# Will this change to a Trainium2 kernel pass its check?

The kernel runs 3 model parts in a row (opt, t5dec, granited) on the 8 cores of one Trainium2 chip. It is written with Tile and Bass and kept as a source tree under src/, which a build step joins into one file. The check builds it, runs it in the instruction-level simulator with the race detector on, and compares the outputs with a reference. The source before the change passes.

## The change

~~~diff
--- a/src/common/vectors.py
+++ b/src/common/vectors.py
@@ -1,10 +1,10 @@
 from src.common.consts import boot, const
 from src.common.kit import BF16, F32, G, J, P
 class ByFeature:
-    def __init__(self, kit, vectors):
-        self.kit, self.count = kit, {name: v.shape[0] for name, v in vectors.items()}
+    def __init__(self, kit, name, vectors, ring):
+        self.kit, self.name, self.count = kit, name, {name: v.shape[0] for name, v in vectors.items()}
         self.rows = J * sum(self.count.values())
-        self.raw = kit.arena.tile("row", [self.rows, 4 * P], BF16, 1)
+        self.raw = kit.arena.place(f"raw_{name}", kit.arena.plan[ring][0], [self.rows, 4 * P], BF16)
         at = 0
         for name, v in vectors.items():
             n = J * self.count[name]
@@ -16,7 +16,7 @@
         cols = self.raw[:].rearrange("n (p g) -> n g p", g=G)
         for g in range(G):
             kit.nc.tensor.transpose(ps[:, g * rows : (g + 1) * rows], cols[:, g, :], kit.ident[:rows, :rows])
-        out = const(kit, "v_features", [P, rows // J, J * G], F32)
+        out = const(kit, f"v_{self.name}", [P, rows // J, J * G], F32)
         kit.nc.vector.tensor_copy(out=out[:].rearrange("p n (j g) -> p (n j) g", g=G), in_=ps[:, : G * rows].rearrange("p (g n) -> p n g", g=G))
         at, parts = 0, {}
         for name, n in self.count.items():
--- a/src/opt/chain.py
+++ b/src/opt/chain.py
@@ -8,15 +8,17 @@
 from src.opt.config import CHUNKS, EPS, LAYERS, SCALE
 class Opt:
     def __init__(self, kit):
-        self.kit, self.xs, self.v, self.done, self.result = kit, None, None, Counter(), {}
+        self.kit, self.xs, self.v, self.done, self.result = kit, None, {}, Counter(), {}
         self.stage = Counter()
         self.hids = Permits(2)
     def own_tokens(self):
-        yield from self.kit.stream.need("optxown")
-        yield lambda: self.done[0, "projected"] > 0
+        yield from self.kit.stream.need("optown")
         self.xs = intake.own_tokens(self.kit)
     def take_vectors(self, v):
-        kit, self.v = self.kit, v
+        kit = self.kit
+        self.v |= v
+        if "b_q" not in v:
+            return
         b = const(kit, "o_bq8", [P, LAYERS, 2], F32)
         kit.nc.vector.tensor_scalar(out=b[:], in0=v["b_q"], scalar1=SCALE, scalar2=None, op0=ALU.mult)
         v["b_q"] = b
@@ -32,7 +34,6 @@
         return (yield from residual.share(self.kit, CHUNK, h, c))
     def added(self, c, l, step, bias, m, name):
         kit, tiles = self.kit, range(m.shape[1])
-        yield lambda: self.xs is not None
         new = residual.own(kit, CHUNK, 2 * c + step)
         residual.add_bias(kit, CHUNK, self.xs[c], self.v[bias][:, l, :], new)
         reads = [m, *kit.stream.tiles[name]]
@@ -42,10 +43,11 @@
     def chain(self, c):
         kit, s, done = self.kit, self.kit.stream, self.done
         for l in range(LAYERS):
-            if l:
+            if l or c:
+                yield lambda: self.xs is not None
                 h = yield from self.normed(c, l, "g_a", "b_a")
             else:
-                h = yield from intake.normed(kit, c, lambda: self.v and (self.v["g_a"][:, 0, :], self.v["b_a"][:, 0, :]))
+                h = yield from intake.normed(kit, lambda: (self.v["g_a"][:, 0, :], self.v["b_a"][:, 0, :]))
             yield lambda: l == 0 or done[l - 1, "attended"] == CHUNKS
             if c == 0:
                 self.cache = attention.Cache(kit)
--- a/src/opt/intake.py
+++ b/src/opt/intake.py
@@ -5,25 +5,19 @@
 from src.common.weave import Soon
 from src.opt.config import CHUNKS, EPS
 OWN = CHUNKS * CHUNK.n
-STAGED = [("row", 0), ("t_ck", 0), ("t_cv", 0)]
-def rows(kit, c):
-    ring, k = STAGED[c]
-    tile = kit.arena.place(f"x_rows{c}", kit.arena.plan[ring][k], [P, D], BF16)
-    src = kit.ins["opt_x"][c * P : (c + 1) * P, :]
-    kit.stream.fill(tile, [(tile[:, a : a + D // 2], src[:, a : a + D // 2]) for a in (0, D // 2)])
+WARM = 36
+def first_rows(kit):
+    tile = kit.arena.place("x_rows", kit.arena.plan["t_ck"][0], [P, D], BF16)
+    kit.stream.fill(tile, [(tile[:, a : a + D // 2], kit.ins["opt_x"][:P, a : a + D // 2]) for a in (0, D // 2)])
     return tile
 def own_rows(kit):
     raw = kit.arena.place("x_raw", kit.arena.plan["o_hid"][0], [OWN, D], BF16)
     x, pid = kit.ins["opt_x"], kit.nc.sync.partition_id()
     spans = [(0, FIRST, 0), (FIRST, CHUNK.n - FIRST, CORES * FIRST)] + [(c * CHUNK.n, CHUNK.n, c * P) for c in (1, 2)]
-    for at, own, first in spans:
-        kit.nc.sync.dma_start(out=raw[at : at + own, :], in_=x[bass.ds(pid * own + first, own), :])
+    kit.stream.fill(raw, [(raw[at : at + own, :], x[bass.ds(pid * own + first, own), :]) for at, own, first in spans])
     return raw
-def plan(kit, *names):
-    for n in names:
-        kit.stream.plan(f"optx{n}", 0, lambda n=n: own_rows(kit) if n == "own" else rows(kit, n))
 def own_tokens(kit):
-    raw, ps, out = kit.stream.get("optxown"), kit.arena.turn(), []
+    raw, ps, out = kit.stream.get("optown"), kit.arena.turn(), []
     for k, cols in enumerate(by_feature(raw[:])):
         kit.flip(ps[:, k * OWN : (k + 1) * OWN], cols)
     turned = ps[:, : 16 * OWN].rearrange("p (k c i) -> p c k i", c=CHUNKS, i=CHUNK.n)
@@ -32,20 +26,24 @@
         kit.nc.vector.tensor_copy(out=CHUNK.grid(x[:]), in_=turned[:, c])
         out.append(x)
     return out
-def normed(kit, c, gain_bias):
-    nc, out = kit.nc, kit.boxes.full(c)
-    yield from kit.stream.need(f"optx{c}")
-    x = kit.stream.get(f"optx{c}")
+def warm(kit):
+    acc = kit.arena.acc()
+    for n in range(WARM):
+        kit.nc.tensor.matmul(acc[:, :P], lhsT=kit.ident[:], rhs=kit.ident[:], start=True, stop=True)
+def normed(kit, gain_bias):
+    nc, out = kit.nc, kit.boxes.full(0)
+    yield from kit.stream.need("optx")
+    x = kit.stream.get("optx")
     norm.rows(kit, x[:], EPS)
     yield Soon(5.5)
-    yield lambda: gain_bias() is not None
+    warm(kit)
     gain, bias = gain_bias()
-    order, cols, slots = kit.ident if c else kit.order_0, by_feature(x[:]), CHUNK.slots(out)
+    cols, slots = by_feature(x[:]), CHUNK.slots(out)
     for first in range(0, len(cols), 4):
         acc, tiles = kit.arena.acc(), range(first, first + 4)
         parts = [acc[:, (k - first) * P : (k - first + 1) * P] for k in tiles]
         for k, part in zip(tiles, parts):
-            kit.mm(part, cols[k], order[:])
+            kit.mm(part, cols[k], kit.order_0[:])
         for k, part in zip(tiles, parts):
             g, b = gain[:, k : k + 1], bias[:, k : k + 1]
             if first % 8:
--- a/src/opt/weights.py
+++ b/src/opt/weights.py
@@ -1,17 +1,18 @@
 from src.common import vectors
 from src.common.kit import G, J, P
-def features(kit):
-    return {n: kit.ins["opt_" + n] for n in ("g_a", "b_a", "b_o", "g_m", "b_m", "b_down")}
+FIRST_VECTORS = ("g_a", "b_a")
+def features(kit, first):
+    return {n: kit.ins["opt_" + n] for n in (FIRST_VECTORS if first else ("b_o", "g_m", "b_m", "b_down"))}
 def biases(kit):
-    i = kit.ins
-    rows = [i["opt_" + n].rearrange("l (a p) -> (l a) p", p=P) for n in ("b_q", "b_k", "b_v")]
-    parts = [vectors.interleaved(kit, "b_up", i["opt_b_up"]), vectors.transposed(kit, "b_qkv", rows)]
-    yield [next(p) for p in parts]
-    up, cols = [next(p) for p in parts]
-    v = {"b_up": up}
-    for n, name in enumerate(("b_q", "b_k", "b_v")):
-        v[name] = cols[:, 4 * n : 4 * n + 4].rearrange("p (l a) -> p l a", a=2)
-    yield v
+    rows = [kit.ins["opt_" + n].rearrange("l (a p) -> (l a) p", p=P) for n in ("b_q", "b_k", "b_v")]
+    part = vectors.transposed(kit, "b_qkv", rows)
+    yield next(part)
+    cols = next(part)
+    yield {n: cols[:, 4 * a : 4 * a + 4].rearrange("p (l a) -> p l a", a=2) for a, n in enumerate(("b_q", "b_k", "b_v"))}
+def hidden_biases(kit):
+    part = vectors.interleaved(kit, "b_up", kit.ins["opt_b_up"])
+    yield next(part)
+    yield {"b_up": next(part)}
 def by_feature(w):
     return w.rearrange("(j p g) n -> p j (g n)", j=J, g=G)
 def square(kit, w):
--- a/src/schedule.py
+++ b/src/schedule.py
@@ -37,7 +37,7 @@
     def __init__(self, kit):
         self.kit = kit
         consts.identity(kit)
-        self.features = ByFeature(kit, opt_weights.features(kit) | t5_weights.features(kit))
+        self.features = ByFeature(kit, "first", opt_weights.features(kit, True), "x_out")
         self.biases = opt_weights.biases(kit)
         next(self.biases)
         consts.make(kit)
@@ -46,12 +46,10 @@
         self.loads()
     def loads(self):
         kit = self.kit
-        intake.plan(kit, 0)
-        opt_weights.plan_attention(kit, 0, "vk")
-        intake.plan(kit, "own", 1)
-        opt_weights.plan_attention(kit, 0, "q")
-        intake.plan(kit, 2)
-        opt_weights.plan_attention(kit, 0, "o")
+        kit.stream.plan("optx", 0, lambda: intake.first_rows(kit))
+        opt_weights.plan_attention(kit, 0, "v")
+        kit.stream.plan("optown", 0, lambda: intake.own_rows(kit))
+        opt_weights.plan_attention(kit, 0, "kqo")
         opt_weights.plan_up(kit, 0)
         kit.stream.plan("slower", 0, kit.stream.slower)
         t5_weights.plan_source_weights(kit)
@@ -73,13 +71,19 @@
         for c in (1, 2):
             w.add(lambda c=c: CHUNKS + self.opt.stage[c], self.opt.chain(c))
         w.add(LATE, self.turn_vectors())
-        w.add(LATE, self.opt.own_tokens())
+        w.add(CHUNKS - 1, self.opt.own_tokens())
         w.add(LATE, self.outputs())
         w.run()
     def turn_vectors(self):
-        self.vectors = self.features.turn()
-        yield
-        self.opt.take_vectors(self.vectors | next(self.biases))
+        kit = self.kit
+        yield 1.9
+        self.opt.take_vectors(self.features.turn() | next(self.biases))
+        features = ByFeature(kit, "features", opt_weights.features(kit, False) | t5_weights.features(kit), "x_out")
+        biases = opt_weights.hidden_biases(kit)
+        next(biases)
+        yield 12.0
+        self.vectors = features.turn()
+        self.opt.take_vectors(self.vectors | next(biases))
     def prepare(self):
         kit = self.kit
         yield lambda: self.opt.done[0, "projected"] == 3
~~~

## Review

The change places raw_first, raw_features and x_rows in rings by name, leaves x_raw in o_hid and issues the own-token load through kit.stream.fill. The diff does not show who else lies in those rings. Which lines of src/ name x_out, t_ck, o_hid, the tile row, or call place, and with which ring?

~~~text
$ grep -rnE 'x_out|t_ck|o_hid|"row"|\.place\(|def place|\.plan\[' src
src/schedule.py:32:        kit.rows, kit.scores = Permits(len(kit.arena.plan["row"])), Permits(2)
src/schedule.py:104:        kit.stream.extend(kit.arena.plan["w_rest"])
src/schedule.py:109:        self.kit.stream.extend(self.kit.arena.plan["w_attention"])
src/common/norm.py:24:    squares = arena.place("n_squares", arena.plan["n_sq"][0], [P, D], BF16)
src/common/arena.py:14:    def place(self, name, offset, shape, dtype):
src/common/arena.py:17:        offsets = self.plan[ring]
src/common/arena.py:20:        return self.place(f"{ring}{k}", offsets[k], shape, dtype)
src/common/mailbox.py:3:BOXES = [("box_rows", 4096, 3), ("box_full", 4096, 3), ("box_hidden", 2048, 1), ("box_out", 4096, 2)]
src/common/mailbox.py:10:        self.out_tiles = [tile("box_out", 2048) for _ in range(2)]
src/common/stream.py:8:        self.offsets = kit.arena.plan["w"]
src/common/stream.py:50:        self.tiles[self.name].append(self.kit.arena.place(f"w{k}", self.offsets[k], [P, SLOT], BF16))
src/common/consts.py:7:    units = arena.plan["const"]
src/common/consts.py:12:    return arena.place(name, units[at], shape, dtype)
src/common/vectors.py:7:        self.raw = kit.arena.tile("row", [self.rows, 4 * P], BF16, 1)
src/common/collect.py:3:    x16 = kit.arena.tile("x_out", [P, grp.width], BF16, k)
src/common/collect.py:10:    rows = arena.tile("row", [grp.n, 2048], BF16, slot)
src/common/residual.py:10:    y = arena.tile("row", [grp.total, 2048], BF16, k)
src/t5dec/plan.py:2:    ("t_ck", 4096, 1),
src/t5dec/memory.py:7:        self.k = kit.arena.tile("t_ck", [P, 2, CORES * P], BF16)
src/t5dec/memory.py:37:                mem = kit.arena.tile("row", [P, KT, P], BF16, slot)
src/layout.py:10:    ("row", 4 * KB, 2),
src/layout.py:11:    ("x_out", KB // 2, 4),
src/build.py:181:    def place(name):
src/opt/intake.py:8:STAGED = [("row", 0), ("t_ck", 0), ("t_cv", 0)]
src/opt/intake.py:11:    tile = kit.arena.place(f"x_rows{c}", kit.arena.plan[ring][k], [P, D], BF16)
src/opt/intake.py:16:    raw = kit.arena.place("x_raw", kit.arena.plan["o_hid"][0], [OWN, D], BF16)
src/opt/plan.py:11:    ("o_hid", 2048, 2),
src/opt/ffn.py:8:    hid = arena.tile("o_hid", [P, HT, P], BF16, slot)
~~~

Rings are set in src/layout.py:10-11, src/opt/plan.py:11 and src/t5dec/plan.py:2; x_out is 4 slots of KB // 2, and src/common/collect.py:3 takes slots of it too. The raw tiles of the diff are 4 * P BF16 columns. How does src/layout.py place x_out and its neighbours?

~~~text
$ cat -n src/layout.py | sed -n '1,60p'
1	from src.common.consts import CONSTS
2	from src.common.mailbox import BOXES
3	from src.common.stream import SLOT
4	from src.granited.plan import RINGS as GRANITED
5	from src.opt import plan as opt
6	from src.t5dec import plan as t5
7	LIMIT = 212_700
8	KB = 1024
9	SHARED = [
10	    ("row", 4 * KB, 2),
11	    ("x_out", KB // 2, 4),
12	    ("n_sq", KB, 2),
13	    ("n_t", KB, 2),
14	    ("n_stat", 128, 8),
15	    ("n_part", 128, 4),
16	    ("a_stat", 32, 16),
17	]
18	def stack(plan, base, rings):
19	    for name, size, slots in rings:
20	        assert name not in plan and size % 32 == 0, name
21	        plan[name] = [base + k * size for k in range(slots)]
22	        base += size * slots
23	    return base
24	def slots(base, end):
25	    return [base + 2 * SLOT * k for k in range((end - base) // (2 * SLOT))]
26	def plan():
27	    out = {}
28	    boxes = stack(out, 0, CONSTS)
29	    source = stack(out, boxes, BOXES)
30	    shared = stack(out, source, t5.EARLY)
31	    early = stack(out, shared, SHARED)
32	    later = stack(out, early, opt.RINGS)
33	    assert stack(out, out["a_prob"][0], t5.SCORED) <= later
34	    stack(out, later, [("boot", KB // 2, 9)])
35	    tail = stack(out, later, t5.RINGS)
36	    end = stack(out, tail, opt.TAIL)
37	    assert stack(out, tail, GRANITED) <= end
38	    out["w"] = slots(-(-end // 32) * 32, LIMIT)
39	    out["w_attention"] = slots(source, shared) + slots(early, later)
40	    out["w_rest"] = slots(out["w_attention"][-1] + 2 * SLOT, tail)
41	    return out
~~~

The grep showed src/schedule.py:32, 104 and 109 touching the stream and the row permits, and the diff reorders loads and turn_vectors in the same file. Which tasks run beside turn_vectors, and at which rank?

~~~text
$ cat -n src/schedule.py | sed -n '1,80p'
1	from contextlib import ExitStack
2	from concourse import mybir
3	from src.common import collect, consts
4	from src.common.arena import Arena
5	from src.common.exchange import Exchange
6	from src.common.groups import CHUNK, FIRST
7	from src.common.kit import CORES, TABLES, P, Kit
8	from src.common.mailbox import Mailboxes
9	from src.common.pipeline import Pipeline
10	from src.common.stream import Stream
11	from src.common.vectors import ByFeature
12	from src.common.weave import Permits, Weaver
13	from src.granited import weights as granite_weights
14	from src.granited.layer import Granite
15	from src.layout import plan
16	from src.opt import intake
17	from src.opt import weights as opt_weights
18	from src.opt.chain import Opt
19	from src.t5dec import weights as t5_weights
20	from src.t5dec.layer import Layer as T5
21	SENDS = 60
22	E = mybir.EngineType
23	BY_HAND = {E.PE, E.Activation, E.DVE, E.Pool}
24	LOADS, CRITICAL, CHUNKS, SOURCE, KEYS, LATE = 0, 1, 10, 15, 16, 20
25	def run(tc, ins, outs):
26	    kit = Kit(tc, ins, outs)
27	    with ExitStack() as stack:
28	        kit.arena = Arena(kit, stack, plan())
29	        kit.boxes = Mailboxes(kit)
30	        kit.exchange = Exchange(kit, stack, kit.boxes.all, SENDS)
31	        kit.weaver, kit.stream, kit.pipeline = Weaver(kit), Stream(kit), Pipeline(kit)
32	        kit.rows, kit.scores = Permits(len(kit.arena.plan["row"])), Permits(2)
33	        stack.enter_context(tc.manual_schedule(engines=BY_HAND))
34	        kit.nc.scalar.preload_act_table_set(TABLES)
35	        Program(kit).run()
36	class Program:
37	    def __init__(self, kit):
38	        self.kit = kit
39	        consts.identity(kit)
40	        self.features = ByFeature(kit, opt_weights.features(kit) | t5_weights.features(kit))
41	        self.biases = opt_weights.biases(kit)
42	        next(self.biases)
43	        consts.make(kit)
44	        consts.masks(kit)
45	        self.opt = Opt(kit)
46	        self.loads()
47	    def loads(self):
48	        kit = self.kit
49	        intake.plan(kit, 0)
50	        opt_weights.plan_attention(kit, 0, "vk")
51	        intake.plan(kit, "own", 1)
52	        opt_weights.plan_attention(kit, 0, "q")
53	        intake.plan(kit, 2)
54	        opt_weights.plan_attention(kit, 0, "o")
55	        opt_weights.plan_up(kit, 0)
56	        kit.stream.plan("slower", 0, kit.stream.slower)
57	        t5_weights.plan_source_weights(kit)
58	        t5_weights.plan_source(kit, 0)
59	        opt_weights.plan_down(kit, 0)
60	        opt_weights.plan_attention(kit, 1, "vkqo")
61	        t5_weights.plan_source(kit, 1)
62	        opt_weights.plan_up(kit, 1)
63	        opt_weights.plan_down(kit, 1)
64	        for q in (2, 3):
65	            t5_weights.plan_source(kit, q)
66	        t5_weights.plan_layer(kit)
67	        granite_weights.plan(kit)
68	    def run(self):
69	        kit, w = self.kit, self.kit.weaver
70	        w.add(LOADS, kit.stream.loader())
71	        w.add(CRITICAL, self.critical())
72	        w.add(SOURCE, self.prepare())
73	        for c in (1, 2):
74	            w.add(lambda c=c: CHUNKS + self.opt.stage[c], self.opt.chain(c))
75	        w.add(LATE, self.turn_vectors())
76	        w.add(LATE, self.opt.own_tokens())
77	        w.add(LATE, self.outputs())
78	        w.run()
79	    def turn_vectors(self):
80	        self.vectors = self.features.turn()
~~~

The lines show x_out as 4 slots of 512 bytes, so a raw tile of 4 * P BF16 columns (1024 bytes at P = 128) spans slots 0 and 1; before the change turn_vectors and own_tokens run at LATE, while how the weaver orders its tasks is still unseen. In src/opt/chain.py, named by the diff, which reads of self.v and self.xs still carry a wait?

~~~text
$ cat -n src/opt/chain.py | sed -n '8,87p'
8	from src.opt.config import CHUNKS, EPS, LAYERS, SCALE
9	class Opt:
10	    def __init__(self, kit):
11	        self.kit, self.xs, self.v, self.done, self.result = kit, None, None, Counter(), {}
12	        self.stage = Counter()
13	        self.hids = Permits(2)
14	    def own_tokens(self):
15	        yield from self.kit.stream.need("optxown")
16	        yield lambda: self.done[0, "projected"] > 0
17	        self.xs = intake.own_tokens(self.kit)
18	    def take_vectors(self, v):
19	        kit, self.v = self.kit, v
20	        b = const(kit, "o_bq8", [P, LAYERS, 2], F32)
21	        kit.nc.vector.tensor_scalar(out=b[:], in0=v["b_q"], scalar1=SCALE, scalar2=None, op0=ALU.mult)
22	        v["b_q"] = b
23	    def passed(self, l, *names):
24	        for n in names:
25	            self.done[l, n] += 1
26	            if self.done[l, n] == CHUNKS:
27	                self.kit.stream.free(f"opt{l}{n}")
28	    def normed(self, c, l, gain, bias):
29	        h = self.kit.arena.tile("h_own", [P, CHUNK.width], BF16, c)
30	        pair = lambda: (self.v[gain][:, l, :], self.v[bias][:, l, :])
31	        yield from norm.layer_norm(self.kit, CHUNK, self.xs[c][:], pair, EPS, h[:], c)
32	        return (yield from residual.share(self.kit, CHUNK, h, c))
33	    def added(self, c, l, step, bias, m, name):
34	        kit, tiles = self.kit, range(m.shape[1])
35	        yield lambda: self.xs is not None
36	        new = residual.own(kit, CHUNK, 2 * c + step)
37	        residual.add_bias(kit, CHUNK, self.xs[c], self.v[bias][:, l, :], new)
38	        reads = [m, *kit.stream.tiles[name]]
39	        rows = yield from residual.send_sums(kit, CHUNK, [m[:, a, :] for a in tiles], kit.stream.get(name), reads, c)
40	        self.stage[c] += 1
41	        self.xs[c] = residual.fold(kit, CHUNK, rows, new, new)
42	    def chain(self, c):
43	        kit, s, done = self.kit, self.kit.stream, self.done
44	        for l in range(LAYERS):
45	            if l:
46	                h = yield from self.normed(c, l, "g_a", "b_a")
47	            else:
48	                h = yield from intake.normed(kit, c, lambda: self.v and (self.v["g_a"][:, 0, :], self.v["b_a"][:, 0, :]))
49	            yield lambda: l == 0 or done[l - 1, "attended"] == CHUNKS
50	            if c == 0:
51	                self.cache = attention.Cache(kit)
52	            names = [f"opt{l}{n}" for n in "qkv"]
53	            yield from s.need(*names)
54	            bias = {n: self.v[n][:, l, :] for n in ("b_q", "b_k", "b_v")}
55	            q = yield from attention.project(kit, h, c, [s.get(n) for n in names], bias, self.cache)
56	            done[l, "projected"] += 1
57	            self.passed(l, *"qkv")
58	            yield lambda: done[l, "projected"] > c
59	            mix = yield from attention.mix(kit, q, c, self.cache)
60	            done[l, "attended"] += 1
61	            yield from s.need(f"opt{l}o")
62	            yield from self.added(c, l, 1, "b_o", mix, f"opt{l}o")
63	            self.passed(l, "o")
64	            h = yield from self.normed(c, l, "g_m", "b_m")
65	            yield from s.need(f"opt{l}up")
66	            yield self.hids.free
67	            slot = self.hids.take()
68	            hid = yield from ffn.hidden(kit, h, s.get(f"opt{l}up"), self.v["b_up"][:, l, :], slot)
69	            self.passed(l, "up")
70	            yield from s.need(f"opt{l}down")
71	            yield from self.added(c, l, 0, "b_down", hid, f"opt{l}down")
72	            self.hids.give(slot)
73	            self.passed(l, "down")
74	        self.result[c] = self.xs[c]
~~~

Chain.py:18-22 stored v itself in self.v, so v["b_q"] = b reached the readers at line 54; with self.v |= v that line writes another dictionary. Open hazards: the unscaled b_q, b_o and b_up read before the second turn, xs read before own_tokens, and overlap of raw tiles with x_out slots. Which lines use b_q, SCALE and bias?

~~~text
$ grep -rnE 'b_q|SCALE|bias\[|b_k|bias=' src/opt
src/opt/chain.py:8:from src.opt.config import CHUNKS, EPS, LAYERS, SCALE
src/opt/chain.py:21:        kit.nc.vector.tensor_scalar(out=b[:], in0=v["b_q"], scalar1=SCALE, scalar2=None, op0=ALU.mult)
src/opt/chain.py:22:        v["b_q"] = b
src/opt/chain.py:54:            bias = {n: self.v[n][:, l, :] for n in ("b_q", "b_k", "b_v")}
src/opt/intake.py:50:            g, b = gain[:, k : k + 1], bias[:, k : k + 1]
src/opt/intake.py:52:                nc.scalar.activation(out=slots[k], in_=CHUNK.tokens(part), func=ACT.Identity, scale=g, bias=b)
src/opt/config.py:4:SCALE = 0.125
src/opt/attention.py:5:from src.opt.config import COLS, SCALE
src/opt/attention.py:21:            b = bias["b_" + name][:, a : a + 1]
src/opt/attention.py:25:                out, scale = (q[:, a, :], SCALE) if name == "q" else (cache.k[:, a, c * P : (c + 1) * P], 1.0)
src/opt/attention.py:26:                nc.scalar.activation(out=out, in_=part, func=ACT.Identity, scale=scale, bias=b)
src/opt/weights.py:7:    rows = [i["opt_" + n].rearrange("l (a p) -> (l a) p", p=P) for n in ("b_q", "b_k", "b_v")]
src/opt/weights.py:8:    parts = [vectors.interleaved(kit, "b_up", i["opt_b_up"]), vectors.transposed(kit, "b_qkv", rows)]
src/opt/weights.py:12:    for n, name in enumerate(("b_q", "b_k", "b_v")):
src/opt/ffn.py:17:                nc.scalar.activation(out=hid[:, m, :], in_=out, func=ACT.Relu, bias=b_up[:, m : m + 1])
~~~

Attention.py:21-26 and SCALE = 0.125 at config.py:4 show q built with scale SCALE and bias b, so an unscaled b_q would not match the scaled sum; b's exact path needs lines 10-30. First the build-order hazards: what do a numeric yield such as 1.9 and 12.0, and Soon(5.5), mean to the weaver?

~~~text
$ grep -rnE . src/common/weave.py
1:class Soon(float):
2:    pass
3:class Task:
4:    def __init__(self, gen, rank):
5:        self.gen, self.rank, self.ready, self.cond, self.soon = gen, rank, 0.0, None, False
6:    def runnable(self):
7:        return self.cond is None or self.cond()
8:class Weaver:
9:    def __init__(self, kit):
10:        self.kit, self.now, self.tasks = kit, 0.0, []
11:    def add(self, rank, gen):
12:        task = Task(gen, rank if callable(rank) else lambda: rank)
13:        task.ready = self.now
14:        self.tasks.append(task)
15:    def pick(self):
16:        able = [t for t in self.tasks if t.runnable()]
17:        assert able, f"at {self.now:.0f} us every task waits for another"
18:        self.now = max(self.now, min(t.ready for t in able))
19:        return min((t for t in able if t.ready <= self.now), key=lambda t: (not t.soon, t.rank()))
20:    def run(self):
21:        while self.tasks:
22:            task = self.pick()
23:            before = self.kit.pe
24:            try:
25:                item = next(task.gen)
26:            except StopIteration:
27:                self.tasks.remove(task)
28:                item = None
29:            self.now += self.kit.pe - before
30:            task.soon = isinstance(item, Soon)
31:            task.cond, task.ready = (item, self.now) if callable(item) else (None, self.now + (item or 0.0))
32:class Permits:
33:    def __init__(self, n):
34:        self.open = list(range(n))
35:    def free(self):
36:        return bool(self.open)
37:    def take(self):
38:        return self.open.pop(0)
39:    def give(self, k):
40:        self.open.append(k)
~~~

Weave.py:19-31 answers it: a number sets ready to now plus that number, now advances by the growth of kit.pe during a step, Soon gives priority once ready, and a callable blocks until true. So whether take_vectors precedes the unguarded gain_bias() depends on when kit.stream.need("optx") opens. How do need, fill and loader in src/common/stream.py set that time, and what does a fill hand to Tile?

~~~text
$ cat -n src/common/stream.py | sed -n '1,80p'
1	import math
2	from src.common.kit import BF16, P
3	SLOT = 4096
4	PARTS = 4
5	class Stream:
6	    def __init__(self, kit):
7	        self.kit = kit
8	        self.offsets = kit.arena.plan["w"]
9	        self.open, self.held, self.views, self.tiles, self.due = list(range(len(self.offsets))), {}, {}, {}, {}
10	        self.lanes = [kit.tc.alloc_semaphore(f"lane{n}") for n in range(3)]
11	        self.loads, self.clock, self.queue = 0, 0.0, []
12	        self.run, self.pace = 512, 3.6
13	        self.stores, self.finished = [], False
14	    def plan(self, name, slots, load):
15	        self.queue.append((name, slots, load))
16	    def slower(self):
17	        self.lanes, self.run, self.pace = self.lanes[:2], 256, 4.8
18	    def loader(self):
19	        while self.queue:
20	            name, slots, load = self.queue.pop(0)
21	            if slots:
22	                yield lambda: len(self.open) >= slots
23	            self.name, self.tiles[name] = name, []
24	            self.views[name] = load()
25	            self.due[name] = self.clock
26	            yield
27	        self.finished = True
28	        for out, box in self.stores:
29	            self.kit.nc.sync.dma_start(out=out, in_=box)
30	    def store(self, out, box):
31	        if self.finished:
32	            self.kit.nc.sync.dma_start(out=out, in_=box)
33	        else:
34	            self.stores.append((out, box))
35	    def need(self, *names):
36	        yield lambda: all(n in self.views for n in names)
37	        yield max(0.0, max(self.due[n] for n in names) - self.kit.weaver.now)
38	    def get(self, name):
39	        return self.views[name]
40	    def free(self, *names):
41	        for n in names:
42	            self.open += self.held.pop(n)
43	            del self.views[n]
44	    def extend(self, offsets):
45	        self.open += range(len(self.offsets), len(self.offsets) + len(offsets))
46	        self.offsets = self.offsets + offsets
47	    def slot(self):
48	        k = self.open.pop(0)
49	        self.held.setdefault(self.name, []).append(k)
50	        self.tiles[self.name].append(self.kit.arena.place(f"w{k}", self.offsets[k], [P, SLOT], BF16))
51	        return self.tiles[self.name][-1]
52	    def fill(self, tile, moves):
53	        sync = self.kit.nc.sync
54	        lane = self.lanes[self.loads % len(self.lanes)]
55	        self.loads += 1
56	        size = sum(math.prod(src.shape) for _, src in moves) / (P * SLOT)
57	        self.clock = max(self.clock, self.kit.weaver.now) + self.pace * size
58	        with self.kit.tc.tile_critical(name=f"load{self.loads}", done={(lane, 16 * len(moves)): [tile]}):
59	            for out, src in moves:
60	                sync.dma_start(out=out, in_=src).then_inc(lane, 16)
61	    def flat(self, src):
62	        n, tile = src.shape[1], self.slot()
63	        ways = max(1, min(4, n // self.run))
64	        runs = [t.rearrange("p (r n) -> p r n", n=n if ways == 1 else self.run) for t in (tile[:, :n], src)]
65	        self.fill(tile, [[r[:, a::ways, :] for r in runs] for a in range(ways)])
66	        return tile[:, :n]
67	    def blocks(self, src):
68	        _, a, n = src.shape
69	        tile = self.slot()
70	        view = tile[:, : a * n].rearrange("p (a n) -> p a n", n=n)
71	        runs = [(at, min(at + self.run, n)) for at in range(0, n, self.run)]
72	        step = a if len(runs) > 1 else -(-a // PARTS)
73	        self.fill(tile, [[t[:, b : b + step, at:end] for t in (view, src)] for at, end in runs for b in range(0, a, step)])
74	        return view
~~~

Stream.py:35-37 and 56-58 give x_rows size 0.5 if D is 2048, so due is 3.6 * 0.5 = 1.8; Soon(5.5) then follows, likely later than 1.9. Lines 58-60 show Tile handed done = (lane, 16 * moves) for each filled tile. Back to the grep hits attention.py:21-26: how exactly is bias["b_q"] combined with the projection, and which path can bypass it?

~~~text
$ cat -n src/opt/attention.py | sed -n '1,60p'
1	from src.common.attend import attend
2	from src.common.groups import CHUNK
3	from src.common.kit import ACT, ALU, BF16, P
4	from src.common.project import feature_major
5	from src.opt.config import COLS, SCALE
6	class Cache:
7	    def __init__(self, kit):
8	        self.k = kit.arena.tile("o_k", [P, 2, 384], BF16)
9	        self.v = kit.arena.tile("o_v", [P, 3, COLS], BF16)
10	def project(kit, h, c, w, bias, cache):
11	    nc, arena = kit.nc, kit.arena
12	    slots = CHUNK.slots(h)
13	    q = arena.tile("q", [P, 2, P], BF16, c)
14	    vt = arena.tile("o_vt", [P, 2, P], BF16, c)
15	    for name, mat in zip("vkq", (w[2], w[1], w[0])):
16	        acc = arena.acc()
17	        parts = [acc[:, a * P : (a + 1) * P] for a in range(2)]
18	        for a, part in enumerate(parts):
19	            feature_major(kit, CHUNK.tokens(part), mat, a * P, slots)
20	        for a, part in enumerate(parts):
21	            b = bias["b_" + name][:, a : a + 1]
22	            if name == "v":
23	                nc.vector.tensor_scalar(out=vt[:, a, :], in0=part, scalar1=b, scalar2=None, op0=ALU.add)
24	            else:
25	                out, scale = (q[:, a, :], SCALE) if name == "q" else (cache.k[:, a, c * P : (c + 1) * P], 1.0)
26	                nc.scalar.activation(out=out, in_=part, func=ACT.Identity, scale=scale, bias=b)
27	        yield
28	    tp = arena.turn()
29	    for a in range(2):
30	        kit.flip(tp[:, a * P : (a + 1) * P], vt[:, a, :])
31	    kit.evac(cache.v[:, c, :], tp[:, :COLS])
32	    yield 0.5
33	    return q
34	def mix(kit, q, c, cache):
35	    out = kit.arena.tile("mix", [P, 2, P], BF16, c)
36	    value = lambda j, head: cache.v[:, j, 64 * head : 64 * head + 64]
37	    yield kit.scores.free
38	    permit = kit.scores.take()
39	    yield from attend(kit, permit, q, cache.k, value, c + 1, kit.causal if c else kit.causal_0, out)
40	    kit.scores.give(permit)
41	    return out
~~~

Attention.py:21-26 answers it: q leaves one activation with scale 0.125 on the sum and b added after, and no line between bypasses b, so b must already hold SCALE times b_q. Memory hazards stay open: raw_first and raw_features share x_out slots 0 and 1. What does place in src/common/arena.py hand the pool for a tile?

~~~text
$ cat -n src/common/arena.py | sed -n '1,50p'
1	from concourse import bass
2	from src.common.kit import BF16, F32, P
3	BANK = 2048
4	ACC, SCORE, TURN = (0, 1, 2), (3, 5), (7,)
5	class Arena:
6	    def __init__(self, kit, stack, plan):
7	        tc = kit.tc
8	        self.sbuf = stack.enter_context(tc.tile_pool(name="arena", bufs=1))
9	        self.psum = stack.enter_context(tc.tile_pool(name="banks", bufs=1, space=bass.MemoryType.PSUM))
10	        self.plan, self.count = plan, {}
11	    def next(self, ring, slots):
12	        n = self.count[ring] = self.count.get(ring, -1) + 1
13	        return n % slots
14	    def place(self, name, offset, shape, dtype):
15	        return self.sbuf.tile(list(shape), dtype, name=name, tag=name, offset=offset)
16	    def tile(self, ring, shape, dtype, k=None):
17	        offsets = self.plan[ring]
18	        if k is None:
19	            k = self.next(ring, len(offsets))
20	        return self.place(f"{ring}{k}", offsets[k], shape, dtype)
21	    def banks(self, kind, banks, shape, dtype, k=None):
22	        k = banks[self.next(kind, len(banks)) if k is None else k]
23	        return self.psum.tile(list(shape), dtype, name=f"{kind}{k}", tag=f"{kind}{k}", offset=k * BANK)
24	    def acc(self):
25	        return self.banks("acc", ACC, [P, 512], F32)
26	    def score(self, k):
27	        return self.banks("sc", SCORE, [P, 2, 512], F32, k)
28	    def turn(self):
29	        return self.banks("tp", TURN, [P, 1024], BF16)
~~~

Arena.py:14-20 shows that place hands the pool a tag, a name and a fixed offset; those lines do not show how equal bytes are ordered, so x_out reuse stays open. The second open item is const space, for v_first, v_features and o_bq8 among others. In src/common/consts.py, how do const and boot allocate?

~~~text
$ cat -n src/common/consts.py | sed -n '1,60p'
1	from src.common.groups import CHUNK, FIRST
2	from src.common.kit import ALU, BF16, CORES, D, F32, P, X
3	MASKED = -1.0e30
4	CONSTS = [("const", 32, 280)]
5	def const(kit, name, shape, dtype):
6	    arena = kit.arena
7	    units = arena.plan["const"]
8	    need = -(-shape[-1] * (shape[1] if len(shape) == 3 else 1) * (4 if dtype == F32 else 2) // 32)
9	    at = arena.count.get("const", 0)
10	    assert at + need <= len(units), name
11	    arena.count["const"] = at + need
12	    return arena.place(name, units[at], shape, dtype)
13	def boot(kit, width=P, dtype=F32, rows=P):
14	    return kit.arena.tile("boot", [rows, width], dtype)
15	def identity(kit):
16	    nc = kit.nc
17	    ones = kit.ones = boot(kit)
18	    nc.vector.memset(ones[:], 1.0)
19	    kit.ident32 = const(kit, "c_ident", [P, P], F32)
20	    nc.gpsimd.affine_select(out=kit.ident32[:], in_=ones[:], pattern=[[-1, P]], base=0, channel_multiplier=1, compare_op=ALU.is_equal, fill=0.0)
21	    kit.ident = const(kit, "c_ident16", [P, P], BF16)
22	    nc.vector.tensor_copy(out=kit.ident[:], in_=kit.ident32[:])
23	def make(kit):
24	    nc, ones = kit.nc, kit.ones
25	    kit.mean = const(kit, "c_mean", [P, P], F32)
26	    nc.vector.tensor_scalar(out=kit.mean[:], in0=ones[:], scalar1=1.0 / D, scalar2=None, op0=ALU.mult)
27	    kit.eps = {}
28	    for e in (1e-5, 1e-6):
29	        kit.eps[e] = const(kit, f"c_eps{e}", [P, 1], F32)
30	        nc.vector.memset(kit.eps[e][:], e)
31	    kit.pick = pick(kit, CHUNK)
32	def pick(kit, grp):
33	    wide = boot(kit, grp.n)
34	    kit.nc.vector.tensor_reduce(out=wide[:], in_=kit.ident32[:].rearrange("p (r i) -> p i r", r=CORES), axis=X, op=ALU.add)
35	    out = const(kit, "c_pick", [P, grp.n], BF16)
36	    kit.nc.vector.tensor_copy(out=out[:], in_=wide[:])
37	    return out
38	def halves(kit, src, name):
39	    out = []
40	    for first in (0, 64):
41	        t = const(kit, f"{name}{first}", [P, P], BF16)
42	        for half in (0, 64):
43	            eng = kit.nc.vector if first == half else kit.nc.gpsimd
44	            eng.tensor_copy(out=t[half : half + 64, :], in_=src[first : first + 64, :])
45	        out.append(t)
46	    return out
47	def masks(kit):
48	    nc = kit.nc
49	    zeros, plain = boot(kit), boot(kit)
50	    nc.gpsimd.memset(zeros[:], 0.0)
51	    nc.gpsimd.affine_select(out=plain[:], in_=zeros[:], pattern=[[-1, P]], base=0, channel_multiplier=1, compare_op=ALU.is_ge, fill=MASKED)
52	    kit.half = halves(kit, kit.ident32, "c_half")
53	    kit.causal = halves(kit, plain, "c_causal")
54	    token, mixed, own = boot(kit), boot(kit), boot(kit, 1)
55	    grid = token[:].rearrange("p (r i) -> p r i", r=CORES)
56	    nc.gpsimd.iota(grid[:, :, :FIRST], pattern=[[FIRST, CORES], [1, FIRST]], base=0, channel_multiplier=0, allow_small_or_imprecise_dtypes=True)
57	    nc.gpsimd.iota(grid[:, :, FIRST:], pattern=[[CHUNK.n - FIRST, CORES], [1, CHUNK.n - FIRST]], base=CORES * FIRST, channel_multiplier=0, allow_small_or_imprecise_dtypes=True)
58	    nc.gpsimd.iota(own[:], pattern=[[0, 1]], base=0, channel_multiplier=1, allow_small_or_imprecise_dtypes=True)
59	    kit.order_0 = const(kit, "c_order_0", [P, P], BF16)
60	    nc.vector.tensor_scalar(out=kit.order_0[:], in0=token[:], scalar1=own[:], scalar2=None, op0=ALU.is_equal)
~~~

Consts.py:4-14, with arena.py:11-20, show const as a bump allocator of 32-byte units with 280 in all, and boot as a round-robin over its slots with no release call; space for one extra rounding stays likely but unsummed. In src/common/vectors.py, what do interleaved and transposed allocate and read, now that hidden_biases runs in turn_vectors, and how do raw's fills and transposes pair?

~~~text
$ cat -n src/common/vectors.py | sed -n '1,60p'
1	from src.common.consts import boot, const
2	from src.common.kit import BF16, F32, G, J, P
3	class ByFeature:
4	    def __init__(self, kit, vectors):
5	        self.kit, self.count = kit, {name: v.shape[0] for name, v in vectors.items()}
6	        self.rows = J * sum(self.count.values())
7	        self.raw = kit.arena.tile("row", [self.rows, 4 * P], BF16, 1)
8	        at = 0
9	        for name, v in vectors.items():
10	            n = J * self.count[name]
11	            kit.nc.scalar.dma_start(out=self.raw[at : at + n, :], in_=v.rearrange("n (j f) -> (n j) f", j=J))
12	            at += n
13	    def turn(self):
14	        kit, rows = self.kit, self.rows
15	        ps = kit.arena.turn()
16	        cols = self.raw[:].rearrange("n (p g) -> n g p", g=G)
17	        for g in range(G):
18	            kit.nc.tensor.transpose(ps[:, g * rows : (g + 1) * rows], cols[:, g, :], kit.ident[:rows, :rows])
19	        out = const(kit, "v_features", [P, rows // J, J * G], F32)
20	        kit.nc.vector.tensor_copy(out=out[:].rearrange("p n (j g) -> p (n j) g", g=G), in_=ps[:, : G * rows].rearrange("p (g n) -> p n g", g=G))
21	        at, parts = 0, {}
22	        for name, n in self.count.items():
23	            parts[name] = out[:, at : at + n, :]
24	            at += n
25	        return parts
26	def interleaved(kit, name, src):
27	    n, width = src.shape
28	    m = width // P
29	    raw = boot(kit, n * m, BF16)
30	    view = raw[:].rearrange("p (n m) -> p n m", m=m)
31	    kit.nc.scalar.dma_start(out=view, in_=src.rearrange("n (p m) -> p n m", p=P))
32	    yield
33	    out = const(kit, f"v_{name}", [P, n, m], F32)
34	    kit.nc.vector.tensor_copy(out=out[:], in_=view)
35	    yield out
36	def transposed(kit, name, rows):
37	    total, at = sum(r.shape[0] for r in rows), 0
38	    raw = boot(kit, P, BF16)
39	    for r in rows:
40	        kit.nc.scalar.dma_start(out=raw[at : at + r.shape[0], :], in_=r)
41	        at += r.shape[0]
42	    yield
43	    ps = kit.arena.turn()
44	    kit.nc.tensor.transpose(ps[:, :total], raw[:total, :], kit.ident[:total, :total])
45	    out = const(kit, f"v_{name}", [P, total], F32)
46	    kit.nc.vector.tensor_copy(out=out[:], in_=ps[:, :total])
47	    yield out
~~~

Vectors.py:13-47 answer it: interleaved takes a boot tile and loads it on the scalar queue, turn transposes raw and copies it to const; later x_out use remains unread. For the b_q and x_out hazards: does any other line of src/ write or rescale self.v["b_q"], and which lines use x_out?

~~~text
$ grep -rnE 'take_vectors|\.v\[|self\.v\b|opt\.v\b|b_q8|COLS\b.*=|\bD\b.*= |def (square|plan_attention)|stream\.plan\(f"opt|load = |collect\.|x_out' src
src/schedule.py:82:        self.opt.take_vectors(self.vectors | next(self.biases))
src/schedule.py:100:        self.x0 = collect.rounded(kit, CHUNK, opt.result[0], 0)
src/schedule.py:102:        self.x1 = collect.rounded(kit, CHUNK, x, 1)
src/schedule.py:115:        yield from collect.send(self.kit, CHUNK, self.x1, self.spans(self.kit.outs[1], box), lambda: self.granite.layer == 0)
src/schedule.py:122:        yield from collect.send(kit, CHUNK, self.x0, self.spans(y0, box.out_tiles[0]))
src/schedule.py:124:        self.late = [collect.rounded(kit, CHUNK, opt.result[c], 1 + c) for c in (1, 2)]
src/schedule.py:129:            yield from collect.send(kit, CHUNK, self.late[c - 1], [span], lull, lambda: kit.exchange.arrived)
src/common/norm.py:17:def square(kit, grp, x):
src/common/kit.py:11:D = 2048
src/common/mailbox.py:3:BOXES = [("box_rows", 4096, 3), ("box_full", 4096, 3), ("box_hidden", 2048, 1), ("box_out", 4096, 2)]
src/common/mailbox.py:10:        self.out_tiles = [tile("box_out", 2048) for _ in range(2)]
src/common/stream.py:20:            name, slots, load = self.queue.pop(0)
src/common/collect.py:3:    x16 = kit.arena.tile("x_out", [P, grp.width], BF16, k)
src/t5dec/config.py:3:COLS = 256
src/t5dec/memory.py:8:        self.v = kit.arena.tile("t_cv", [P, CORES, COLS], BF16)
src/t5dec/memory.py:27:        kit.evac(self.v[:, b, :], acc[:, :COLS])
src/t5dec/cross_attention.py:12:    part = acc[:, :COLS].rearrange("p (a t) -> p a t", a=2)
src/t5dec/cross_attention.py:37:            kit.mm(mixed, mem.v[:, j, 64 * h : 64 * h + 64], turned[:, j, :], j == 0, j == SOURCE - 1)
src/layout.py:11:    ("x_out", KB // 2, 4),
src/opt/chain.py:11:        self.kit, self.xs, self.v, self.done, self.result = kit, None, None, Counter(), {}
src/opt/chain.py:18:    def take_vectors(self, v):
src/opt/chain.py:19:        kit, self.v = self.kit, v
src/opt/chain.py:30:        pair = lambda: (self.v[gain][:, l, :], self.v[bias][:, l, :])
src/opt/chain.py:37:        residual.add_bias(kit, CHUNK, self.xs[c], self.v[bias][:, l, :], new)
src/opt/chain.py:48:                h = yield from intake.normed(kit, c, lambda: self.v and (self.v["g_a"][:, 0, :], self.v["b_a"][:, 0, :]))
src/opt/chain.py:54:            bias = {n: self.v[n][:, l, :] for n in ("b_q", "b_k", "b_v")}
src/opt/chain.py:68:            hid = yield from ffn.hidden(kit, h, s.get(f"opt{l}up"), self.v["b_up"][:, l, :], slot)
src/opt/intake.py:24:        kit.stream.plan(f"optx{n}", 0, lambda n=n: own_rows(kit) if n == "own" else rows(kit, n))
src/opt/config.py:5:COLS = 256
src/opt/attention.py:9:        self.v = kit.arena.tile("o_v", [P, 3, COLS], BF16)
src/opt/attention.py:31:    kit.evac(cache.v[:, c, :], tp[:, :COLS])
src/opt/attention.py:36:    value = lambda j, head: cache.v[:, j, 64 * head : 64 * head + 64]
src/opt/weights.py:17:def square(kit, w):
src/opt/weights.py:34:def plan_attention(kit, l, names):
src/opt/weights.py:37:        kit.stream.plan(f"opt{l}{n}", 1, lambda n=n, kind=kind: kind(kit, kit.ins["opt_w_" + n][l]))
src/opt/weights.py:39:    kit.stream.plan(f"opt{l}up", 4, lambda: up(kit, l))
src/opt/weights.py:41:    kit.stream.plan(f"opt{l}down", 4, lambda: down(kit, l))
~~~

The last grep shows no line of Opt outside __init__ and take_vectors that writes its self.v, and x_out writes from collect.rounded, called at schedule.py:100 and 124 on opt.result and at line 102 on x. It leaves the shape of each weight unread, so the due time of o stays open. The verdict rests on self.v["b_q"]: does the check report differing outputs?

## Verdict

1. The change splits the vectors into two turns, loads raw tiles into x_out and merges them with self.v |= v.
2. Before, chain.py:19 made self.v and v one dictionary, so v["b_q"] = b at line 22 put the SCALE-multiplied o_bq8 before the reader at line 54. Now |= copies the entries into another dictionary first; the unchanged v["b_q"] = b then reaches the temporary union from turn_vectors. self.v["b_q"] stays unscaled. The second turn returns early without b_q, and the last grep shows no other writer of self.v in Opt after __init__.
3. attention.py:21-26 computes q = 0.125 * sum + b. With b unscaled, the query bias is 1 / 0.125 = 8 times too large in every layer of OPT.
4. Missing g_a: x_rows is due at 3.6 * 0.5 = 1.8, then Soon(5.5) waits until at least 7.3, against 1.9 for the first turn; likely closed.
5. Missing b_o, b_up or xs: the second turn follows 12.0 later, and need("opt0o") likely opens later still; weight shapes were not read, so open but light.
6. x_out slots 0 and 1: collect.rounded writes slot 0 from opt.result[0] (schedule.py:100), set at chain.py:74 after b_down was read from the second turn, and slot 1 from x (schedule.py:102); build order is closed for slot 0 and likely for slot 1, Tile's ordering of the bytes was not read.
7. x_rows in t_ck, the late boot tile and const space were not worked through; open, weighed light. Step 2 weighs most: the kernel likely builds and runs, with wrong outputs.

Forecast: wrong values.

## The check

~~~text
tile_stack_opt_t5dec_granited.py: 44 modules, 1741 lines
Relative error of output 0 in the simulator: 3.975e-01
Relative error of output 1 in the simulator: 4.608e-01
Relative error of output 2 in the simulator: 4.504e-01
E   AssertionError: relative error 3.975047e-01 > 2e-2 in output 0
E   assert 0.3975046700572181 < 0.02
1 failed
~~~

## Finding the cause

The check ran and answered it: the three outputs differ by 0.3975, 0.4608 and 0.4504 against the limit 0.02, without naming b_q, so the bias is a likely cause. In the changed src/opt/chain.py, in what order do self.v |= v and the SCALE copy stand?

~~~text
$ cat -n src/opt/chain.py | sed -n '8,62p'
8	from src.opt.config import CHUNKS, EPS, LAYERS, SCALE
9	class Opt:
10	    def __init__(self, kit):
11	        self.kit, self.xs, self.v, self.done, self.result = kit, None, {}, Counter(), {}
12	        self.stage = Counter()
13	        self.hids = Permits(2)
14	    def own_tokens(self):
15	        yield from self.kit.stream.need("optown")
16	        self.xs = intake.own_tokens(self.kit)
17	    def take_vectors(self, v):
18	        kit = self.kit
19	        self.v |= v
20	        if "b_q" not in v:
21	            return
22	        b = const(kit, "o_bq8", [P, LAYERS, 2], F32)
23	        kit.nc.vector.tensor_scalar(out=b[:], in0=v["b_q"], scalar1=SCALE, scalar2=None, op0=ALU.mult)
24	        v["b_q"] = b
25	    def passed(self, l, *names):
26	        for n in names:
27	            self.done[l, n] += 1
28	            if self.done[l, n] == CHUNKS:
29	                self.kit.stream.free(f"opt{l}{n}")
30	    def normed(self, c, l, gain, bias):
31	        h = self.kit.arena.tile("h_own", [P, CHUNK.width], BF16, c)
32	        pair = lambda: (self.v[gain][:, l, :], self.v[bias][:, l, :])
33	        yield from norm.layer_norm(self.kit, CHUNK, self.xs[c][:], pair, EPS, h[:], c)
34	        return (yield from residual.share(self.kit, CHUNK, h, c))
35	    def added(self, c, l, step, bias, m, name):
36	        kit, tiles = self.kit, range(m.shape[1])
37	        new = residual.own(kit, CHUNK, 2 * c + step)
38	        residual.add_bias(kit, CHUNK, self.xs[c], self.v[bias][:, l, :], new)
39	        reads = [m, *kit.stream.tiles[name]]
40	        rows = yield from residual.send_sums(kit, CHUNK, [m[:, a, :] for a in tiles], kit.stream.get(name), reads, c)
41	        self.stage[c] += 1
42	        self.xs[c] = residual.fold(kit, CHUNK, rows, new, new)
43	    def chain(self, c):
44	        kit, s, done = self.kit, self.kit.stream, self.done
45	        for l in range(LAYERS):
46	            if l or c:
47	                yield lambda: self.xs is not None
48	                h = yield from self.normed(c, l, "g_a", "b_a")
49	            else:
50	                h = yield from intake.normed(kit, lambda: (self.v["g_a"][:, 0, :], self.v["b_a"][:, 0, :]))
51	            yield lambda: l == 0 or done[l - 1, "attended"] == CHUNKS
52	            if c == 0:
53	                self.cache = attention.Cache(kit)
54	            names = [f"opt{l}{n}" for n in "qkv"]
55	            yield from s.need(*names)
56	            bias = {n: self.v[n][:, l, :] for n in ("b_q", "b_k", "b_v")}
57	            q = yield from attention.project(kit, h, c, [s.get(n) for n in names], bias, self.cache)
58	            done[l, "projected"] += 1
59	            self.passed(l, *"qkv")
60	            yield lambda: done[l, "projected"] > c
61	            mix = yield from attention.mix(kit, q, c, self.cache)
62	            done[l, "attended"] += 1
~~~

The lines show the merge at chain.py:19 before the scaled tile exists, then v["b_q"] = b at line 24 on the argument alone; line 56 reads self.v, so b_q stays unscaled there. No wait lies between lines 19 and 24. Does storing the scaled tile in self.v bring the three errors under the limit?

The message names output 0 with relative error 0.3975 against 0.02; outputs 1 and 2 differ as well. In src/opt/chain.py, line 19 copies the entries of v into self.v. Lines 22-23 then make o_bq8 as SCALE times b_q, and line 24 stores it under b_q in v, a temporary union built by turn_vectors, instead of self.v. Line 56 reads self.v["b_q"], still the unscaled columns. attention.py:26 computes q as 0.125 times the sum plus this bias, so the bias weighs 8 times too much and shifts the scores of each layer. Before the change, self.v and v were the same dictionary, so the same assignment reached the reader. The replacement of self.v = v by self.v |= v set it off.

~~~diff
--- a/src/opt/chain.py
+++ b/src/opt/chain.py
@@ -21,7 +21,7 @@
             return
         b = const(kit, "o_bq8", [P, LAYERS, 2], F32)
         kit.nc.vector.tensor_scalar(out=b[:], in0=v["b_q"], scalar1=SCALE, scalar2=None, op0=ALU.mult)
-        v["b_q"] = b
+        self.v["b_q"] = b
     def passed(self, l, *names):
         for n in names:
             self.done[l, n] += 1
~~~

The kernel should build and run without a race or deadlock as it did with the unpatched change, and the three outputs likely fall below the relative error limit of 0.02, since q then gets SCALE times b_q again and no other fault has been found in the read lines.

~~~text
tile_stack_opt_t5dec_granited.py: 44 modules, 1741 lines
Relative error of output 0 in the simulator: 5.028e-03
Relative error of output 1 in the simulator: 6.655e-03
Relative error of output 2 in the simulator: 7.549e-03
1 passed
~~~

## Why

In src/opt/chain.py the changed take_vectors copies the entries of v into self.v with self.v |= v, then stores the scaled tile o_bq8 by v["b_q"] = b, in a dictionary that chain does not read. Chain takes self.v["b_q"], still unscaled, and attention.py:26 adds it to 0.125 times the projection, so the query bias is 8 times too large. The changed kernel ran and gave relative errors of 0.3975, 0.4608 and 0.4504; with the single line changed to self.v["b_q"] = b, they fell to 0.0050, 0.0067 and 0.0075 and the check passed, which isolates that assignment.

In these runs, the outputs held where the scaled b_q was stored in the dictionary that chain reads, and failed where it was stored only in the one merged from.

Read before the verdict: src/layout.py:1-60, src/schedule.py:1-80, src/opt/chain.py:8-87, src/common/stream.py:1-80, src/opt/attention.py:1-60, src/common/arena.py:1-50, src/common/consts.py:1-60, src/common/vectors.py:1-60.
